# Will this change to a Trainium2 kernel pass its check?

The kernel runs 3 model parts in a row (dino, conformer, roberta) on the 8 cores of one Trainium2 chip. It is written with Tile and Bass and kept as a source tree under src/, which a build step joins into one file. The check builds it, runs it in the instruction-level simulator with the race detector on, and compares the outputs with a reference. The source before the change passes.

## The change

~~~diff
--- a/src/roberta/ffn.py
+++ b/src/roberta/ffn.py
@@ -16,14 +16,15 @@
         k, w = self.k, self.k.w[self.layer, "w_up"]
         w_of = lambda kk, j: w(kk, P * chunks[j], P)
         return Columns(self.nc, dst, per, w_of, lambda kk: k.y_T[:, kk, half(X)], KD)
-    def up_first(self, X):
+    def up_first(self, X, part):
         k = self.k
-        self._begin()
-        for b in range(4):
-            self.ps["up", X, b] = k.bank([P, 4, P])
-        dst = [self.ps["up", X, c // 4][:, c % 4, :] for c in range(KF)]
-        self.hidden = self._hidden(X, dst, range(KF), 4)
-        k.last_pe = self.hidden.by_k(*range(4))
+        if not part:
+            self._begin()
+            for b in range(4):
+                self.ps["up", X, b] = k.bank([P, 4, P])
+            dst = [self.ps["up", X, c // 4][:, c % 4, :] for c in range(KF)]
+            self.hidden = self._hidden(X, dst, range(KF), 4)
+        k.last_pe = self.hidden.by_k(2 * part, 2 * part + 1)
     def up_second(self, X, b):
         self.k.last_pe = self.hidden.rest(range(4, KD), range(4 * b, 4 * b + 4))
     def gelu_four(self, X, b, i):
--- a/src/roberta/guard.py
+++ b/src/roberta/guard.py
@@ -55,33 +55,38 @@
         order = k.banks.free
         k.banks.free = order[::-1]
         with tc.If(self.flag[X] > 0):
-            heads = k.areas["acts"].tile([P, KF, T], BF16, "hT")
-            keys, queries = (heads[0:DH, H * i : H * (i + 1), :] for i in range(2))
-            for what, to, tokens in ((KEYS, keys, slice(0, T)), (QUERIES, queries, half(X))):
-                for par in range(2):
-                    rows = self.sources[what][DH * par : DH * (par + 1), :, tokens]
-                    nc.vector.tensor_copy(to[:, par::2, tokens], rows)
-            s, turned, out = k.bank([P, T]), k.bank([P, KO, P], BF16), k.bank([P, DH])
+            sums, turned = k.bank([P, 512]), k.bank([P, KO, P], BF16)
+            s, out = sums[:, 0:T], sums[:, T : T + DH]
             tile = lambda name, *shape: k.areas["small"].tile([P, *shape], BF16, f"x_{name}", bufs=1)[:]
-            prob, probT, mix = tile("prob", T), tile("probT", 2, P), tile("mix", H, DH)
-            with tc.For_i(0, H) as h:
-                of_head = lambda x: x[:, bass.ds(h, 1), :].rearrange("p o t -> p (o t)")
-                nc.tensor.matmul(s[:], of_head(queries)[:, half(X)], of_head(keys), start=True, stop=True)
-                soft = RowSoftmax(nc, k.areas["small"], s[:], scale=SCALE)
-                soft.find_max()
-                soft.exp(prob)
-                turn_tiles(nc, lambda kc: turned[:, kc, :], lambda kc: prob[:, half(kc)], k.consts.ident[:], range(2))
-                nc.vector.tensor_copy(probT, turned[:, 0:2, :])
-                v_of = lambda kc: v[:, kc, bass.ds(h, 1), 0:DH].rearrange("p o e -> p (o e)")
-                accumulate(nc, out[:], lambda kc: probT[:, kc, :], v_of, range(2))
-                soft.invert()
-                nc.vector.tensor_scalar_mul(of_head(mix), out[:], soft.inverse[:])
+            prob, probT, mix, queries = tile("prob", T), tile("probT", 2, P), tile("mix", H, DH), tile("queries", H, P)
+            self._by_head(queries[0:DH], QUERIES, slice(0, 4), half(X))
+            for g in range(2):
+                keys = k.areas["probs"].tile([P, 2, 2, 2, P], BF16, "pT")
+                keys = keys[0:DH].rearrange("p a b c t -> p (a b) (c t)")
+                self._by_head(keys, KEYS, slice(2 * g, 2 * g + 2), slice(0, T))
+                with tc.For_i(0, 4) as i:
+                    of_head = lambda x, h: x[:, bass.ds(h, 1), :].rearrange("p o t -> p (o t)")
+                    h = i + 4 * g
+                    nc.tensor.matmul(s, of_head(queries[0:DH], h), of_head(keys, i), start=True, stop=True)
+                    soft = RowSoftmax(nc, k.areas["small"], s, scale=SCALE)
+                    soft.find_max()
+                    soft.exp(prob)
+                    turn_tiles(nc, lambda kc: turned[:, kc, :], lambda kc: prob[:, half(kc)], k.consts.ident[:], range(2))
+                    nc.vector.tensor_copy(probT, turned[:, 0:2, :])
+                    v_of = lambda kc: of_head(v[:, kc, :, 0:DH], h)
+                    accumulate(nc, out, lambda kc: probT[:, kc, :], v_of, range(2))
+                    soft.invert()
+                    nc.vector.tensor_scalar_mul(of_head(mix, h), out, soft.inverse[:])
             rows = mix.rearrange("p h e -> p (h e)")
             chunk = lambda c: rows[:, P * c : P * (c + 1)]
             turn_tiles(nc, lambda c: turned[:, c, :], chunk, k.consts.ident[:], range(KO))
             for c in range(KO):
                 add_bias(nc, mixT[:, c, :], turned[:, c, :], bias_of(c), False)
-            for t in (s, turned, out):
+            for t in (sums, turned):
                 k.release(t)
         k.banks.free = order
+    def _by_head(self, to, what, chunks, tokens):
+        for par in range(2):
+            rows = self.sources[what][DH * par : DH * (par + 1), chunks, tokens]
+            self.nc.vector.tensor_copy(to[:, par::2, :], rows)
 
--- a/src/roberta/plan.py
+++ b/src/roberta/plan.py
@@ -8,7 +8,7 @@
     Area("x_in", 4),
     Area("keep", 49),
     Area("raw", 8),
-    Area("small", 11, whole=True, bufs=2),
+    Area("small", 13, whole=True, bufs=2),
     Area("acts", 12),
     Area("probs", 4, bufs=2),
     Area("z", 4, bufs=2),
--- a/src/roberta/stages.py
+++ b/src/roberta/stages.py
@@ -11,7 +11,7 @@
     PVA0 DA0 STB0 PB0 z1 flA PVA1 DA1 xTA0 xcA0@a STB1 PB1 z1 flB xTA1 xcA1 z1 exA OA10 OA11 uA1@a OA0 OA1 uA0@a
     RB1 RB0 PVB0 DB0 PVB1 DB1 z1 xTB0 xcB0@a z1 xTB1 xcB1@a z1 exB aA1
     norm_columns OB10 OB11 gelu uB1@a OB0 OB1 uB0@a aA0 w16@v gA nA0 z3@A1 z3@A0 tA0 nA1 tA1 eA4@a tA2 eA0 eA6
-    eA1 eA7 eA2 eA3 upA eA5@a yA0 yA1 yA2 geA4 geA5 geA6 geA0 geA1 geA7 yA3 geA12 geA8 geA9 geA2 geA3 geA13
+    eA1 eA7 eA2 eA3 upA0 upA1 eA5@a yA0 yA1 yA2 geA4 geA5 geA6 geA0 geA1 geA7 yA3 geA12 geA8 geA9 geA2 geA3 geA13
     geA10 geA14 geA15 geA11
 """
 ATTENTION = """
@@ -19,9 +19,9 @@
     KA3 ftB2 frB@p feB5@a KeA1@a feB0 feB1 VB0 feB2 feB3 feB6 feB7 KB2 KB3 VeA KB0 KB1 QeA1 KeB1 KeA0@a KeB0@a
     VB1 skA sqA nkA nqA VB2 skB nkB fiA STA0 gaA deA PA0 STA1 PA1 VB3 VeB RA0 RA1
     PVA0 DA0 QB0 flA PVA1 DA1 QB1 QeB0@a xTA0 xcA0@a QB2 xTA1 xcA1 QB3 QeB1@a exA OA0 sqB OA1 uA0@a nqB OA10 fiB gaB OA11 deB
-    uA1 STB0 PB0 STB1 PB1 RB1 RB0 PVB0 DB0 z1 flB PVB1 DB1 aA0 {after_A} xTB0 xcB0@a z1 xTB1 xcB1@a z1 exB aA1 gA@p
-    OB10 OB11 gelu uB1@a OB0 OB1 nA0 nA1 tA0 tA1 tA2 eA0 uB0 eA1 eA6 eA2 eA7 eA4@a eA5@a eA3 upA
-    yA0 geA0 geA1 geA2 geA3 yA1 geA4 yA2 geA8 geA9 geA5 geA10 yA3 geA11 geA6 geA7 geA12 geA13 geA14 geA15
+    uA1 STB0 PB0 STB1 PB1 RB1 RB0 PVB0 z1 flB PVB1 z1 aA0 {after_A} aA1 gA@p DB0 nA0 nA1 tA0 eA0 eA1 xTB0 xcB0@a tA1
+    eA4@a eA5@a tA2 eA6 eA7 eA2 eA3 upA0 DB1 xTB1 xcB1@a gelu upA1 exB OB10 OB11 uB1@a OB0 OB1 uB0 yA0 geA0 geA1 geA2 geA3
+    yA1 geA4 yA2 geA8 geA9 geA5 geA10 yA3 geA11 geA6 geA7 geA12 geA13 geA14 geA15
 """
 def ffn(k, steps, layer, store):
     if layer == 0:
--- a/src/roberta/steps.py
+++ b/src/roberta/steps.py
@@ -73,7 +73,7 @@
             "R": lambda: att.o_residual(X, n),
             "O": lambda: att.o_mm(X, n // 10, n % 10),
             "u": lambda: att.o_send(X, n, on_act),
-            "up": lambda: ffn.up_first(X),
+            "up": lambda: ffn.up_first(X, n),
             "y": lambda: ffn.up_second(X, n),
             "ge": lambda: ffn.gelu_four(X, *divmod(n, 4)),
             "dn": lambda: ffn.down_mm(X, n // 10, range(4 * (n % 10), 4 * (n % 10) + 4)),
~~~

## Review

The diff moves the guard's fallback keys from an "acts" tile named hT to "probs" tiles named pT, and packs s and out into one bank. This look asks what stands around the changed hunk of src/roberta/guard.py: which flag, sources and banks the branch uses.

~~~text
$ cat -n src/roberta/guard.py | sed -n '1,80p'
1	import concourse.bass as bass
2	from src.common.matmul import accumulate, add_bias, turn_tiles
3	from src.common.names import ALU, AXIS, BF16, F32, I32, P
4	from src.common.softmax import RowSoftmax
5	from src.roberta.config import DH, H, KF, KO, T, half
6	SAFE_SCORE = 60.0
7	SCALE = 0.125
8	SAFE_NORM = SAFE_SCORE / SCALE
9	KEYS, QUERIES = range(2)
10	def place(k):
11	    nc, keep = k.nc, k.areas["keep"]
12	    k.head_rows = keep.tile([P, 2], BF16, "head_rows")
13	    nc.vector.memset(k.head_rows[:], 0.0)
14	    for par in range(2):
15	        nc.vector.memset(k.head_rows[DH * par : DH * (par + 1), par : par + 1], 1.0)
16	class Guard:
17	    def __init__(self, k, qT, kT):
18	        self.k, self.nc, self.sources = k, k.nc, (kT, qT)
19	        small = lambda name, X, dtype=F32, rows=P: k.areas["small"].tile([rows, 1], dtype, f"{name}{X}")
20	        self.top, self.scale = ([small(name, X) for X in range(2)] for name in ("top", "scale"))
21	        self.too_large = [small("too_large", X, BF16) for X in range(2)]
22	        self.unsafe = [small("unsafe", X, I32, 1) for X in range(2)]
23	        self.squares, self.bank, self.flag = {}, None, {}
24	    def square(self, what, X):
25	        proof = int((what, X) == (QUERIES, 1))
26	        if proof not in self.squares:
27	            tile = self.k.areas["acts"].tile([P, KF, T], BF16, "hT")
28	            self.squares[proof] = tile[:, 0:8, :].rearrange("p (w c) t -> p w c t", w=2)
29	        x, to = self.sources[what][:, :, half(X)], self.squares[proof][:, what, :, half(X)]
30	        self.nc.vector.tensor_tensor(out=to, in0=x, in1=x, op=ALU.mult)
31	    def norms(self, what, X):
32	        if self.bank is None:
33	            self.bank, self.n = self.k.bank([P, 512]), 0
34	        squares = self.squares[int((what, X) == (QUERIES, 1))]
35	        for c in range(4):
36	            out = self.bank[:, self.n : self.n + 2]
37	            self.n += 2
38	            self.k.mm(out, squares[:, what, c, half(X)], self.k.head_rows[:], True, True)
39	    def find(self, X):
40	        self.nc.vector.reduce_max(out=self.top[X][:], in_=self.bank[:, 0 : self.n], axis=AXIS.X)
41	        others = self.top[0][:] if X else 0.0
42	        self.nc.vector.tensor_scalar(self.too_large[X][:], self.top[X][:], others, SAFE_NORM, ALU.max, ALU.is_gt)
43	    def gather(self, X):
44	        self.k.mm(self.bank[:, 64:65], self.k.consts.ones[:], self.too_large[X][:], True, True)
45	    def decide(self, X):
46	        found, tensor_scalar = self.bank[:, 64:65], self.nc.vector.tensor_scalar
47	        tensor_scalar(self.scale[X][:], found, 0.5, SCALE, ALU.is_le, ALU.mult)
48	        tensor_scalar(self.unsafe[X][:], found[0:1], 0.5, None, ALU.is_gt)
49	        self.k.release(self.bank)
50	        self.bank = None
51	    def load_flag(self, X):
52	        self.flag[X] = self.nc.values_load(self.unsafe[X][:], min_val=0, max_val=1)
53	    def exact(self, X, v, mixT, bias_of):
54	        k, nc, tc = self.k, self.nc, self.k.tc
55	        order = k.banks.free
56	        k.banks.free = order[::-1]
57	        with tc.If(self.flag[X] > 0):
58	            heads = k.areas["acts"].tile([P, KF, T], BF16, "hT")
59	            keys, queries = (heads[0:DH, H * i : H * (i + 1), :] for i in range(2))
60	            for what, to, tokens in ((KEYS, keys, slice(0, T)), (QUERIES, queries, half(X))):
61	                for par in range(2):
62	                    rows = self.sources[what][DH * par : DH * (par + 1), :, tokens]
63	                    nc.vector.tensor_copy(to[:, par::2, tokens], rows)
64	            s, turned, out = k.bank([P, T]), k.bank([P, KO, P], BF16), k.bank([P, DH])
65	            tile = lambda name, *shape: k.areas["small"].tile([P, *shape], BF16, f"x_{name}", bufs=1)[:]
66	            prob, probT, mix = tile("prob", T), tile("probT", 2, P), tile("mix", H, DH)
67	            with tc.For_i(0, H) as h:
68	                of_head = lambda x: x[:, bass.ds(h, 1), :].rearrange("p o t -> p (o t)")
69	                nc.tensor.matmul(s[:], of_head(queries)[:, half(X)], of_head(keys), start=True, stop=True)
70	                soft = RowSoftmax(nc, k.areas["small"], s[:], scale=SCALE)
71	                soft.find_max()
72	                soft.exp(prob)
73	                turn_tiles(nc, lambda kc: turned[:, kc, :], lambda kc: prob[:, half(kc)], k.consts.ident[:], range(2))
74	                nc.vector.tensor_copy(probT, turned[:, 0:2, :])
75	                v_of = lambda kc: v[:, kc, bass.ds(h, 1), 0:DH].rearrange("p o e -> p (o e)")
76	                accumulate(nc, out[:], lambda kc: probT[:, kc, :], v_of, range(2))
77	                soft.invert()
78	                nc.vector.tensor_scalar_mul(of_head(mix), out[:], soft.inverse[:])
79	            rows = mix.rearrange("p h e -> p (h e)")
80	            chunk = lambda c: rows[:, P * c : P * (c + 1)]
~~~

The branch ran on an acts tile hT and three banks; square in lines 24-30 also takes an hT from acts. The diff allocates pT from probs and four x_ tiles from small. This look asks where pT, hT and the probs and small areas are used in src/, and where Area is defined.

~~~text
$ grep -rnE '"pT"|"hT"|areas\["(probs|acts|small)"\]|class Area|class Arena|Area\(|areas =|def bank|def release' src
src/dino/plan.py:9:    Area("keep", 13, whole=True),
src/dino/plan.py:10:    Area("x_in", 23),
src/dino/plan.py:11:    Area("ln1", 14),
src/dino/plan.py:12:    Area("attention", 74),
src/dino/plan.py:13:    Area("exps", 12),
src/dino/plan.py:14:    Area("exact", 22),
src/dino/plan.py:15:    Area("mlp", 48),
src/dino/plan.py:16:    Area("ln2", 6),
src/dino/plan.py:17:    Area("gates", 4, bufs=3),
src/dino/plan.py:18:    Area("down", 1, bufs=3),
src/dino/plan.py:19:    Area("turned_ps", banks=2),
src/dino/plan.py:20:    Area("qk_ps", banks=6, bufs=2),
src/dino/plan.py:21:    Area("attention_ps", banks=8),
src/dino/plan.py:22:    Area("mlp_ps", banks=8),
src/dino/plan.py:23:    Area("down_ps", banks=5, bufs=5),
src/dino/plan.py:24:    Area("rows_ps", banks=2, bufs=2),
src/common/arena.py:48:class Arena:
src/common/arena.py:55:class Area:
src/common/arena.py:104:    def bank(self, shape, dtype=F32, n=1):
src/common/arena.py:113:    def release(self, t):
src/common/matmul.py:13:def bank_slices(tiles, n, per):
src/common/program.py:14:        self.consts = Constants(self.nc, self.arena.areas("program", Area("constants", 3, whole=True))["constants"])
src/roberta/norm.py:11:        self.moments = Moments(k.prog, k.areas["small"], 3, EPS)
src/roberta/start.py:25:        k.last_pe = k.vec.make(i, ps[:], k.consts.ident, k.areas["small"])
src/roberta/guard.py:19:        small = lambda name, X, dtype=F32, rows=P: k.areas["small"].tile([rows, 1], dtype, f"{name}{X}")
src/roberta/guard.py:27:            tile = self.k.areas["acts"].tile([P, KF, T], BF16, "hT")
src/roberta/guard.py:58:            heads = k.areas["acts"].tile([P, KF, T], BF16, "hT")
src/roberta/guard.py:65:            tile = lambda name, *shape: k.areas["small"].tile([P, *shape], BF16, f"x_{name}", bufs=1)[:]
src/roberta/guard.py:70:                soft = RowSoftmax(nc, k.areas["small"], s[:], scale=SCALE)
src/roberta/plan.py:8:    Area("x_in", 4),
src/roberta/plan.py:9:    Area("keep", 49),
src/roberta/plan.py:10:    Area("raw", 8),
src/roberta/plan.py:11:    Area("small", 11, whole=True, bufs=2),
src/roberta/plan.py:12:    Area("acts", 12),
src/roberta/plan.py:13:    Area("probs", 4, bufs=2),
src/roberta/plan.py:14:    Area("z", 4, bufs=2),
src/roberta/plan.py:15:    Area("zn", 4, bufs=2),
src/roberta/plan.py:16:    Area("residuals", 6, bufs=3),
src/roberta/plan.py:39:        vectors = [load.on(self.nc.scalar) for load in self.vec.loads(self.areas["small"])]
src/roberta/plan.py:71:    def bank(self, shape, dtype=F32, n=1):
(59 lines in all)
~~~

The listing put Area at src/common/arena.py line 55 and Arena at 48, and the roberta plan gives small 11, acts 12 and probs 4 with bufs 2; it did not show a writer of the probs tile pT. This look asks how a tile of an area is placed, what whole and bufs mean, and how bank and release hand out PSUM.

~~~text
$ cat -n src/common/arena.py | sed -n '40,119p'
40	    def give(self, at):
41	        n, _ = self.taken.pop(at)
42	        self.space.give(at, n)
43	    def map(self):
44	        return "\n".join(f"  {at:6d} {n:6d} {who}" for at, (n, who) in sorted(self.taken.items()))
45	    def place(self, at, shape, dtype, name, bufs=1, tag=None):
46	        self.tags += 1
47	        return self.pool.tile(shape, dtype, name=name, tag=tag or f"{name}.{self.tags}", bufs=bufs, offset=at)
48	class Arena:
49	    def __init__(self, tc, stack):
50	        size = free_sbuf_bytes_per_partition(tc) // GRAIN * GRAIN
51	        self.sbuf = Memory(stack.enter_context(tc.sbuf_pool(name="sbuf", bufs=1)), size, GRAIN)
52	        self.psum = Memory(stack.enter_context(tc.psum_pool(name="psum", bufs=1)), BANK * BANKS, BANK)
53	    def areas(self, layer, *areas):
54	        return {a.name: Lease(self.psum if a.banks else self.sbuf, layer, a) for a in areas}
55	class Area:
56	    def __init__(self, name, kib=0, banks=0, whole=False, bufs=1):
57	        self.name, self.banks, self.whole, self.bufs = name, banks, whole, bufs
58	        self.size = BANK * banks or 1024 * kib
59	class Ring:
60	    def __init__(self, at, size, bufs, tag):
61	        self.at, self.size, self.bufs, self.tag = at, size, bufs, tag
62	class Lease:
63	    def __init__(self, memory, layer, area):
64	        self.memory, self.area, self.name = memory, area, f"{layer} {area.name}"
65	        self.rings, self.used, self.at = {}, 0, None
66	    def tile(self, shape, dtype, name, tag=None, bufs=None):
67	        tag, bufs = tag or name, bufs or self.area.bufs
68	        if tag not in self.rings:
69	            size = self.memory.grains(bytes_of(shape, dtype))
70	            self.memory.tags += 1
71	            self.rings[tag] = Ring(self._take(size * bufs, tag), size, bufs, f"{self.name}.{tag}.{self.memory.tags}")
72	        ring = self.rings[tag]
73	        assert bytes_of(shape, dtype) <= ring.size, f"{name}: larger than the first tile of {ring.tag}"
74	        return self.memory.place(ring.at, shape, dtype, name, ring.bufs, ring.tag)
75	    def _take(self, n, tag):
76	        self.used += n
77	        if self.used > self.area.size:
78	            raise MemoryError(f"{self.name}: {self.used} bytes with {tag}, its plan says {self.area.size}")
79	        if not self.area.whole:
80	            return self.memory.take(n, f"{self.name}.{tag}")
81	        if self.at is None:
82	            self.at = self.memory.take(self.area.size, self.name)
83	        return self.at + self.used - n
84	    def end(self, *tags):
85	        if self.area.whole:
86	            assert not tags, "it ends as a whole"
87	            self.memory.give(self.at)
88	            self.rings, self.used, self.at = {}, 0, None
89	            return
90	        for tag in tags or list(self.rings):
91	            ring = self.rings.pop(tag)
92	            self.used -= ring.size * ring.bufs
93	            self.memory.give(ring.at)
94	    def __enter__(self):
95	        return self
96	    def __exit__(self, kind, *_):
97	        if kind is None:
98	            self.end()
99	class BankQueue:
100	    def __init__(self, psum):
101	        self.psum, self.at = psum, psum.take(BANK * BANKS, "banks")
102	        self.free = list(range(BANKS))
103	        self.held = {}
104	    def bank(self, shape, dtype=F32, n=1):
105	        free = self.free
106	        starts = [b for b in free if n == 1 or (b % 2 == 0 and b + 1 in free)]
107	        first = min(starts, key=lambda b: max(free.index(b + i) for i in range(n)))
108	        for i in range(n):
109	            free.remove(first + i)
110	        t = self.psum.place(self.at + BANK * first, shape, dtype, f"b{first}")
111	        self.held[id(t)] = (t, range(first, first + n))
112	        return t
113	    def release(self, t):
114	        self.free.extend(self.held.pop(id(t))[1])
115	    def order(self):
116	        ((_, (held,)),) = self.held.values()
117	        self.free.sort(key=lambda b: (b // 2 != held // 2, b))
118	    def end(self):
119	        assert not self.held
~~~

The earlier grep showed the roberta areas at src/roberta/plan.py lines 8 to 16 and a second bank method at line 71 of that file. This look asks which areas the roberta plan opens.

~~~text
$ cat -n src/roberta/plan.py | sed -n '1,80p'
1	from src.common.arena import Area
2	from src.common.names import BF16, F32, P
3	from src.common.program import Layer
4	from src.common.stream import weight
5	from src.common.vectors import ColumnBlocks, PoolVectors
6	from src.roberta.config import D, H, KD, NL, T, VP
7	AREAS = (
8	    Area("x_in", 4),
9	    Area("keep", 49),
10	    Area("raw", 8),
11	    Area("small", 11, whole=True, bufs=2),
12	    Area("acts", 12),
13	    Area("probs", 4, bufs=2),
14	    Area("z", 4, bufs=2),
15	    Area("zn", 4, bufs=2),
16	    Area("residuals", 6, bufs=3),
17	)
18	WEIGHTS = {
19	    "w_k": (2, 16, True), "w_q": (2, 16, True), "w_v": (2, 4, True),
20	    "w_o": (1, 4, False), "w_up": (1, 32, False), "w_down": (1, 4, False),
21	}
22	VECTOR_BLOCKS = ((("b_q", "b_k", "b_v", "b_up"), P), (("g_a", "b_a"), P), (("g_m", "b_m"), 2 * P))
23	PLACES = ((64, 0), (96, 32))
24	class Roberta(Layer):
25	    def __init__(self, prog, ins, out):
26	        super().__init__(prog, "roberta", AREAS, ins, out)
27	        self.x_in = self.areas["x_in"].tile([P, 2, D], BF16, "x_in")
28	        self.u, self.res, self.fin, self.x_ps, self.rows, self.counted = {}, {}, {}, {}, {}, {}
29	        self.last_pe = self.last_sum = None
30	        self.plan_loads()
31	    def plan_loads(self):
32	        self.w = {}
33	        for layer in range(NL):
34	            for name, (per, reads, packed) in WEIGHTS.items():
35	                if name == "w_down" and layer == NL - 1:
36	                    reads += 1
37	                self.w[layer, name] = weight(f"{name}{layer}", self.ins[name][layer, :, :], per, packed, reads)
38	        self.vec = ColumnBlocks(self.nc, self.ins, *VECTOR_BLOCKS)
39	        vectors = [load.on(self.nc.scalar) for load in self.vec.loads(self.areas["small"])]
40	        self.stream.plan(*vectors, *self.w.values())
41	    def place(self):
42	        keep = self.areas["keep"]
43	        self.x_T, self.y_T = (keep.tile([P, KD, T], BF16, n) for n in ("x_T", "y_T"))
44	        self.v_tiles = [keep.tile([P, 2, H, VP], BF16, f"v{i}") for i in range(2)]
45	        self.recv = [keep.tile([P, D], BF16, f"recv{i}") for i in range(4)]
46	        for X in range(2):
47	            self.u[0, X] = self.u[1, X] = keep.tile([P, D], BF16, f"u{X}")
48	    def bias(self, name, layer, c, n=1):
49	        return self.vec(name, layer * self.vec.block_of(name).count(name) // NL + c, n)
50	    def affine(self, site, layer, kk):
51	        return tuple(self.vec(name, layer * KD + kk) for name in (("g_a", "b_a"), ("g_m", "b_m"))[site])
52	    def load_rows(self):
53	        ins, raw = self.ins, PoolVectors(self.nc, self.areas["raw"], 4, D)
54	        self.raw = raw
55	        raw.load(0, 3, ins["b_o"][0:1, :])
56	        for names, places in zip((("g_a", "b_a"), ("g_m", "b_m")), PLACES):
57	            for name, p in zip(names, places):
58	                raw.load(p, 0, ins[name][:, :])
59	        self.bo_row = self.areas["z"].tile([P, D], BF16, "bo_row", tag="z")
60	        raw.spread(self.bo_row[:], 0, 3)
61	        raw.load(PLACES[0][1], 0, ins["b_down"][:, :], add=True)
62	        raw.load(PLACES[1][1], 0, ins["b_o"][1:NL, :], add=True)
63	    def spread_rows(self):
64	        for layer in range(NL):
65	            for site in range(2):
66	                tiles = [self.areas["keep"].tile([P, D], BF16, f"row_{what}{site}{layer}") for what in "gs"]
67	                for t, p in zip(tiles, PLACES[site]):
68	                    self.raw.spread(t[:], p, layer)
69	                self.rows[site, layer] = tiles
70	        self.areas["raw"].end()
71	    def bank(self, shape, dtype=F32, n=1):
72	        return self.banks.bank(shape, dtype, n)
73	    def release(self, t):
74	        self.banks.release(t)
75	    def mm(self, out, lhsT, rhs, start, stop, **kwargs):
76	        self.last_pe = self.nc.tensor.matmul(out, lhsT=lhsT, rhs=rhs, start=start, stop=stop, **kwargs)
77	        return self.last_pe
78	    def transpose(self, out, in_):
79	        self.last_pe = self.nc.tensor.transpose(out, in_, self.consts.ident[:])
80	        return self.last_pe
~~~

src/common/arena.py lines 66-74 answer placement: a tag owns one ring of bufs slots, refused by an assert if a later tile is larger than the first, and the tag carries the slot reuse. Guard.exact in the diff takes pT with probs. This look asks in src/roberta/attention.py who else writes, reads and still holds probs tiles.

~~~text
$ cat -n src/roberta/attention.py | sed -n '30,109p'
30	        w_of = lambda kk, j: w(kk, P * (2 * groups[0] + j), P)
31	        return Columns(self.nc, dst, 2, w_of, lambda kk: k.x_T[:, kk, half(X)], KD)
32	    def qk_mm(self, name, X, c):
33	        g, i = divmod(c, 2)
34	        if i == 0:
35	            self.sums[name, X, g] = self._qk_sums(name, X, g)
36	        self.k.last_pe = self.sums[name, X, g].whole(i)
37	    def qk_by_k(self, name, X, q):
38	        if q == 0:
39	            self.sums[name, X] = self._qk_sums(name, X, 0, 1)
40	        self.k.last_pe = self.sums[name, X].by_k(2 * q, 2 * q + 1)
41	    def qk_evac(self, name, X, g, on_act):
42	        k, ps, bias = self.k, self.ps[name, X, g], {"w_q": "b_q", "w_k": "b_k"}[name]
43	        dst = self.qT if name == "w_q" else self.kT
44	        cs = slice(2 * g, 2 * g + 2)
45	        if name == "w_q" and self.layer == 0:
46	            at = dst[:].rearrange("p c (x t) -> p c x t", t=P)[:, cs, swapped(k, X), :].rearrange("p c o t -> p c (o t)")
47	            both = spread_inner(k.bias(bias, self.layer, 2 * g, 2), P)
48	            self.nc.vector.tensor_tensor(out=at, in0=ps[:], in1=both, op=ALU.add)
49	        elif on_act:
50	            for i in range(2):
51	                c = 2 * g + i
52	                add_bias(self.nc, dst[:, c, half(X)], ps[:, i, :], k.bias(bias, self.layer, c), True)
53	        else:
54	            both = spread_inner(k.bias(bias, self.layer, 2 * g, 2), P)
55	            self.nc.vector.tensor_tensor(out=dst[:, cs, half(X)], in0=ps[:], in1=both, op=ALU.add)
56	        k.release(ps)
57	    def probs_mm(self, X, g):
58	        k = self.k
59	        st = self.ps["st", X, g] = k.bank([P, 2, 2, 2, P], n=2)
60	        for pair in range(2):
61	            c = 2 * g + pair
62	            for kc in range(2):
63	                for par in range(2):
64	                    rows = slice(64 * par, 64 * (par + 1))
65	                    keys, queries = self.kT[rows, c, half(kc)], self.qT[rows, c, half(X)]
66	                    k.mm(st[:, par, pair, kc, :], keys, queries, True, True)
67	    def probs_exp(self, X, g):
68	        k, st = self.k, self.ps["st", X, g]
69	        p = self.pT[X, g] = k.areas["probs"].tile([P, 2, 2, 2, P], BF16, "pT")
70	        flat = lambda t: t[:].rearrange("p a b c q -> p (a b c q)")
71	        self.nc.scalar.activation(out=flat(p), in_=flat(st), func=ACTF.Exp, scale=self.guard.scale[X][:])
72	        k.release(st)
73	    def values(self, X, g):
74	        k = self.k
75	        ps = self.ps["pv", X, g] = k.bank([P, 4, VP])
76	        for i in range(4):
77	            pair, par = divmod(i, 2)
78	            for kc in range(2):
79	                v = self.v[:, kc, 4 * g + i, 0 : DH + 1]
80	                k.mm(ps[:, i, 0 : DH + 1], self.pT[X, g][:, par, pair, kc, :], v, kc == 0, kc == 1)
81	    def divide(self, X, g):
82	        k, ps = self.k, self.ps["pv", X, g]
83	        mix = self.mix[X, g] = k.areas["small"].tile([P, 256], BF16, "mix")
84	        rec = k.areas["small"].tile([P, 4], ps.dtype, "rec")
85	        self.nc.vector.reciprocal(rec[:], ps[:, :, DH])
86	        divide(self.nc, mix[:].rearrange("p (h e) -> p h e", h=4), ps[:, :, 0:DH], rec[:])
87	        k.release(ps)
88	    def mix_T(self, X, g):
89	        k = self.k
90	        if X not in self.mixT:
91	            self.mixT[X] = k.areas["small"].tile([P, KO, P], BF16, "mixT")
92	        ps = self.ps["xT", X, g] = k.bank([P, 2, P], BF16)
93	        for j in range(2):
94	            k.transpose(ps[:, j, :], self.mix[X, g][:, P * j : P * (j + 1)])
95	    def mix_T_evac(self, X, g, on_act):
96	        k, ps = self.k, self.ps["xT", X, g]
97	        for j in range(2):
98	            c = 2 * g + j
99	            add_bias(self.nc, self.mixT[X][:, c, :], ps[:, j, :], k.bias("b_v", self.layer, c), on_act)
100	        k.release(ps)
101	    def exact(self, X):
102	        self.guard.exact(X, self.v, self.mixT[X], lambda c: self.k.bias("b_v", self.layer, c))
103	    def o_residual(self, X, ch):
104	        k = self.k
105	        ps = self.ps["o", X, ch] = k.bank([P, 512])
106	        k.last_pe = add_rows(self.nc, ps[:], k.consts.half_ident[:], k.res[0, X][:, col(ch)], first=True)
107	    def o_mm(self, X, ch, g):
108	        k, ps, w = self.k, self.ps["o", X, ch], self.k.w[self.layer, "w_o"]
109	        for kk in (2 * g, 2 * g + 1):
~~~

src/roberta/attention.py line 69 answers: probs_exp takes the same pT tag, and values reads pT[X, g] at line 80. Open hazards: exact taking slots still to be read by PVB0 and PVB1, deferred divides holding mixes and banks, small overflowing 13 KiB, up accumulation split by other PE work. This look asks for the step orders in src/roberta/stages.py.

~~~text
$ cat -n src/roberta/stages.py | sed -n '1,60p'
1	from src.common.arena import BankQueue
2	from src.common.home import HOME_SENT
3	from src.common.names import ALU
4	from src.roberta.config import NL
5	from src.roberta.steps import Steps
6	from src.roberta.traffic import open_block
7	FIRST = """
8	    TA0 cA0@a kA0 TA1 cA1@a qA0 kA1 TA2 cA2@a qA1 kA2 TA3 cA3@a columns qA2 kA3 qA3 KeA0@a KeA1@a QeA0 QeA1
9	    VA0 VA1 TB0 cB0 TB1 cB1@a TB2 cB2 TB3 cB3@a skA VA2 VA3 VeA@a rsA kB0 kB1 kB2 kB3 nkA KeB0@a KeB1@a rsB qB0 qB1
10	    qB2 qB3 QeB1 QeB0 skB VB0 nkB VB1 sqA nqA VB2 fiA STA0 gaA deA PA0 STA1 PA1 VB3 VeB sqB RA0 RA1 nqB fiB gaB deB
11	    PVA0 DA0 STB0 PB0 z1 flA PVA1 DA1 xTA0 xcA0@a STB1 PB1 z1 flB xTA1 xcA1 z1 exA OA10 OA11 uA1@a OA0 OA1 uA0@a
12	    RB1 RB0 PVB0 DB0 PVB1 DB1 z1 xTB0 xcB0@a z1 xTB1 xcB1@a z1 exB aA1
13	    norm_columns OB10 OB11 gelu uB1@a OB0 OB1 uB0@a aA0 w16@v gA nA0 z3@A1 z3@A0 tA0 nA1 tA1 eA4@a tA2 eA0 eA6
14	    eA1 eA7 eA2 eA3 upA eA5@a yA0 yA1 yA2 geA4 geA5 geA6 geA0 geA1 geA7 yA3 geA12 geA8 geA9 geA2 geA3 geA13
15	    geA10 geA14 geA15 geA11
16	"""
17	ATTENTION = """
18	    fuB1 VA0 QA2 QA0 KA2 VA1 KA0 VA2 QA1 KA1 QA3 QeA0@a faB0 faB1 {after_B} fgB@p fnB0 ftB0 fnB1 VA3 ftB1 feB4@a
19	    KA3 ftB2 frB@p feB5@a KeA1@a feB0 feB1 VB0 feB2 feB3 feB6 feB7 KB2 KB3 VeA KB0 KB1 QeA1 KeB1 KeA0@a KeB0@a
20	    VB1 skA sqA nkA nqA VB2 skB nkB fiA STA0 gaA deA PA0 STA1 PA1 VB3 VeB RA0 RA1
21	    PVA0 DA0 QB0 flA PVA1 DA1 QB1 QeB0@a xTA0 xcA0@a QB2 xTA1 xcA1 QB3 QeB1@a exA OA0 sqB OA1 uA0@a nqB OA10 fiB gaB OA11 deB
22	    uA1 STB0 PB0 STB1 PB1 RB1 RB0 PVB0 DB0 z1 flB PVB1 DB1 aA0 {after_A} xTB0 xcB0@a z1 xTB1 xcB1@a z1 exB aA1 gA@p
23	    OB10 OB11 gelu uB1@a OB0 OB1 nA0 nA1 tA0 tA1 tA2 eA0 uB0 eA1 eA6 eA2 eA7 eA4@a eA5@a eA3 upA
24	    yA0 geA0 geA1 geA2 geA3 yA1 geA4 yA2 geA8 geA9 geA5 geA10 yA3 geA11 geA6 geA7 geA12 geA13 geA14 geA15
25	"""
26	def ffn(k, steps, layer, store):
27	    if layer == 0:
28	        k.areas["x_in"].end()
29	        scratch = k.consts.scratch[:, 0:1]
30	        k.nc.gpsimd.tensor_tensor(out=scratch, in0=scratch, in1=scratch, op=ALU.add)
31	    steps("w10 rA aB0 aB1 gB nB0 nB1" if layer == 0 else "w14 rA aB0 aB1 gB@p nB0 nB1")
32	    steps("DNA0 DNA1 tB0 eB0 eB1 eB2 eB3 tB1 tB2 eB4 eB5 eB6 eB7 DNA2")
33	    steps.ffn.up(1, range(0, 2))
34	    steps("DNA3 fuA0 fuA1 rB")
35	    steps.ffn.up(1, range(2, 4))
36	    steps("w6")
37	    if layer == 0:
38	        store(4)
39	    steps.ffn.up_pipeline(1, range(4, 9))
40	    steps("faA0 faA1 fgA@p fnA0 fnA1 frA@p")
41	    steps.ffn.up(1, range(9, 10))
42	    steps.ffn.up_pipeline(1, range(10, 15))
43	    steps.ffn.up(1, range(15, 16))
44	    steps("exp dnB0 dnB1 dnB2 dnB3 fuB0 ftA0 feA0 feA1 feA2 feA3 ftA1 ftA2 feA4@a feA5@a feA6@a feA7@a")
45	    steps("dnB10 dnB11 dnB12 dnB13")
46	def last_ffn(k, steps, store):
47	    steps("rA aB0 aB1 gB@p nB0 nB1")
48	    steps("dnA0 dnA1 dnA2 dnA3 fuA0 tB0 eB0 eB1 eB2 eB3 tB1 tB2 eB4 eB5 eB6 eB7")
49	    steps("dnA10 dnA11 dnA12 dnA13 fuA1 rB faA0 faA1 fgA@p")
50	    store(8, k.last_pe)
51	    steps.norm(1, 0).finish_half()
52	    steps.ffn.up(1, range(0, 1))
53	    steps.ffn.up_pipeline(1, range(1, 15))
54	    steps.ffn.up(1, range(15, 16))
55	    steps("exp_ln dnB0 dnB1 dnB2 dnB3 fuB0 dnB20 dnB21 dnB22 dnB23 fuB2 faB0 dnB30 dnB31 dnB32 dnB33 fuB3 faB2 faB3")
56	    steps("fgB@x")
57	    steps.norm(1, 1).finish_half()
58	def layers(k, store):
59	    k.banks = BankQueue(k.arena.psum)
60	    open_block(k)
~~~

src/roberta/attention.py line 69 showed that probs_exp takes each pT and line 80 that values reads it; the diff of src/roberta/steps.py names steps by short tokens. This look asks which tokens call probs_exp, values and exact.

~~~text
$ cat -n src/roberta/steps.py | sed -n '28,100p'
28	        if token == "exp_ln":
29	            return k.prog.preload_exp_ln()
30	        if token in ("columns", "norm_columns"):
31	            return make_columns(k, *((0,) if token == "columns" else (1, 2)))
32	        if weights := re.fullmatch(r"w(\d+)(@v)?", token):
33	            behind = k.last_sum if weights.group(2) else k.last_pe
34	            return k.stream.run_kib(256 * int(weights.group(1)), behind=behind, depth=BRISK)
35	        if throwaway := re.fullmatch(r"z(\d+)(?:@(f?)([AB])(\d))?", token):
36	            n, site, half_name, ch = throwaway.groups()
37	            return k.warm(int(n), k.counted[site == "f", "AB".index(half_name), int(ch)] if half_name else None)
38	        token, _, engine = token.partition("@")
39	        on_act = engine == "a"
40	        kind, half_name, index = re.fullmatch(r"([A-Za-z]+?)([AB])(\d*)", token).groups()
41	        X, n = "AB".index(half_name), int(index or 0)
42	        if kind in ("a", "g", "n", "t", "e", "r", "fa", "fg", "fn", "ft", "fe", "fr"):
43	            site = int(kind[0] == "f")
44	            owner = self.ffn_side() if site else self
45	            return self.norm_step(owner.norm(site, X), site, kind[-1], n, on_act, engine)
46	        return {
47	            "T": lambda: turn_input(k, X, n),
48	            "c": lambda: read_input(k, X, n, on_act),
49	            "k": lambda: att.qk_by_k("w_k", X, n),
50	            "q": lambda: att.qk_by_k("w_q", X, n),
51	            "rs": lambda: start_residual(k, X),
52	            "V": lambda: att.v_mm(X, (2 * n, 2 * n + 1)),
53	            "Ve": lambda: att.v_evac(X, on_act),
54	            "K": lambda: att.qk_mm("w_k", X, n),
55	            "Q": lambda: att.qk_mm("w_q", X, n),
56	            "Ke": lambda: att.qk_evac("w_k", X, n, on_act),
57	            "Qe": lambda: att.qk_evac("w_q", X, n, on_act),
58	            "sk": lambda: att.guard.square(KEYS, X),
59	            "sq": lambda: att.guard.square(QUERIES, X),
60	            "nk": lambda: att.guard.norms(KEYS, X),
61	            "nq": lambda: att.guard.norms(QUERIES, X),
62	            "fi": lambda: att.guard.find(X),
63	            "ga": lambda: att.guard.gather(X),
64	            "de": lambda: att.guard.decide(X),
65	            "fl": lambda: att.guard.load_flag(X),
66	            "ex": lambda: att.exact(X),
67	            "ST": lambda: att.probs_mm(X, n),
68	            "P": lambda: att.probs_exp(X, n),
69	            "PV": lambda: att.values(X, n),
70	            "D": lambda: att.divide(X, n),
71	            "xT": lambda: att.mix_T(X, n),
72	            "xc": lambda: att.mix_T_evac(X, n, on_act),
73	            "R": lambda: att.o_residual(X, n),
74	            "O": lambda: att.o_mm(X, n // 10, n % 10),
75	            "u": lambda: att.o_send(X, n, on_act),
76	            "up": lambda: ffn.up_first(X),
77	            "y": lambda: ffn.up_second(X, n),
78	            "ge": lambda: ffn.gelu_four(X, *divmod(n, 4)),
79	            "dn": lambda: ffn.down_mm(X, n // 10, range(4 * (n % 10), 4 * (n % 10) + 4)),
80	            "DN": lambda: ffn.down_both(X, range(4 * n, 4 * n + 4)),
81	            "fu": lambda: self.ffn_side().ffn.down_send(X, n),
82	        }[kind]()
83	    def norm_step(self, norm, site, kind, n, on_act, engine):
84	        k = self.k
85	        if kind == "e":
86	            return norm.evacuate(n, on_act)
87	        if kind == "r":
88	            return norm.residual(k.nc.gpsimd if engine == "p" else k.nc.vector)
89	        return {
90	            "a": lambda: norm.add(n),
91	            "g": lambda: norm.finish({"p": POW, "x": EXP}.get(engine, NEWTON)),
92	            "n": lambda: norm.normalize(n),
93	            "t": lambda: norm.transpose(n),
94	        }[kind]()
~~~

src/common/arena.py line 47 places each ring tile with pool.tile under a tag, a count of bufs and an offset. What Tile does when a slot is taken again while its former tile has later readers is undecided. This look asks what the docs say of that release and the wait on it.

~~~text
$ grep -rnE '(release|dead|stale|slot|rotat|evict|overwrit).*(tile|buf|pool|wait|tag)' docs
(library or docs, not printed)
~~~

src/roberta/stages.py line 11 lists PB0 and PB1 before exA and line 12 lists PVB0 and PVB1 after it, so exA's two pT tiles follow two unread probabilities; steps.py lines 66-69 match the tokens. The docs listing pointed to docs/trainium-docs/programming-models/02-tile.md lines 33-91. Do offset slots wait for later readers there?

~~~text
$ cat -n docs/trainium-docs/programming-models/02-tile.md | sed -n '26,72p'
(library or docs, not printed)
~~~

The earlier docs grep put slot allocation in docs/trainium-docs/programming-models/02-tile.md lines 224 and 246-247, where a release depends on every accessor; whether an If can be passed by later instructions was not shown. This look asks what that page says of cycles, deadlocks and control-flow blocks for such a release.

~~~text
$ grep -rnE '[Dd]eadlock|cycle of|tc\.If|control flow|program order|after it is released|released tile' docs/trainium-docs/programming-models/02-tile.md
(library or docs, not printed)
~~~

docs/trainium-docs/programming-models/02-tile.md line 48 makes the first write of an offset tile wait for the last use of tiles written earlier on its bytes, and line 206, on manual_schedule regions, reports a deadlock where a pool slot that an instruction needs is freed only further on by the same engine. Whether blocks can be passed was not shown. This look asks where src/ fixes that order and which schedule is installed.

~~~text
$ grep -rnE 'manual_schedule|priority|TileContext|reuse_waits|tile_critical|tc\.block|add_manual_dep|declare_no_dep' src
src/dino/attention.py:86:    with k.tc.tile_critical(name="attention", done=done):
src/schedule.py:24:        with tc.manual_schedule():
src/common/stream.py:80:        with self.tc.tile_critical(name=load.name, done={(sem, 16 * len(copies)): [load.tile]}) as section:
src/common/order.py:4:    tc.add_manual_dep(raw(later), raw(earlier).name, info, reason=reason)
src/common/order.py:6:    tc.declare_no_dep(raw(later), raw(earlier), reason=reason)
src/common/order.py:57:    with layer.tc.tile_critical(name=name, done=done):
src/conformer/mlp.py:47:        with c.tc.tile_critical(name=f"{self.name}_down", done=done):
~~~

The listing shows tc.manual_schedule at src/schedule.py line 24 and no other place in src/; it did not show what runs under it. The tensor engine's order of exA against PVB0 hangs on that. This look asks whether the roberta layer is emitted inside that block and in which order.

~~~text
$ cat -n src/schedule.py | sed -n '1,50p'
1	import contextlib
2	from src.common.names import BF16, P
3	from src.common.program import Program
4	from src.common.stream import BRISK, EASY, STEADY
5	from src.conformer.attention import attention
6	from src.conformer.conv import convolution
7	from src.conformer.mlp_1 import Start, mlp_1
8	from src.conformer.mlp_2 import mlp_2
9	from src.conformer.plan import Conformer
10	from src.conformer.traffic import load_x, open_early, open_late
11	from src.dino.attention import attend
12	from src.dino.down import mlp_down
13	from src.dino.gate_up import rest_of_hidden
14	from src.dino.ln2 import oproj_ln2_gate_up
15	from src.dino.plan import Dino
16	from src.dino.start import ln1_and_qk
17	from src.dino.traffic import open_attention, open_mlp
18	from src.roberta.plan import Roberta
19	from src.roberta.stages import layers
20	from src.roberta.start import prepare
21	def run(tc, ins, outs):
22	    with contextlib.ExitStack() as stack:
23	        schedule = Schedule(Program(tc, stack), ins, outs)
24	        with tc.manual_schedule():
25	            schedule.run_dino()
26	            schedule.run_conformer()
27	            schedule.run_roberta()
28	class Schedule:
29	    def __init__(self, prog, ins, outs):
30	        self.prog, self.ins, self.outs = prog, ins, outs
31	        self.stream, self.backlog = prog.stream, prog.backlog
32	    def run_dino(self):
33	        k = self.dino = Dino(self.prog, self.ins[0], self.outs[0])
34	        k.place_attention()
35	        open_attention(k)
36	        ln1_and_qk(k)
37	        attend(k)
38	        k.place_mlp()
39	        open_mlp(k)
40	        oproj_ln2_gate_up(k)
41	        rest_of_hidden(k)
42	        self.conformer = Conformer(self.prog, self.ins[1], self.outs[1], self.dino.home)
43	        self.conformer.place()
44	        self.conformer.make_constants()
45	        self.stream.upto(self.conformer.f1up, depth=EASY)
46	        self.start = Start(self.conformer)
47	        mlp_down(k, self.beside_down, self.start.turn)
48	    def beside_down(self, i):
49	        if i == 8:
50	            load_x(self.conformer)
~~~

src/schedule.py lines 24-27 answer the question: run_roberta runs inside manual_schedule, called without engines, so each engine keeps the written order. In FIRST, exA stands between PB0/PB1 and PVB0/PVB1. Slots: 2048 bytes each, two in the 4 KiB area, both held by B. Whether the build confirms the cycle also remains open.

## Verdict

1. The change moves exact's keys from the acts tile hT to two pT tiles in probs, moves queries to small, packs scores and output into one bank, splits up_first and reorders ATTENTION.
2. Before, exact took no probs slot; PVB0 and PVB1 could follow exA freely.
3. Now exact shares the tag pT with probs_exp (attention.py line 69). arena.py lines 66-74 give that tag one ring, and plan.py line 13 gives it two slots.
4. ATTENTION: exA stands after PVA1 and before PB0; exB stands after PVB1. The slots are free there, which closes that order.
5. FIRST, stages.py lines 11-12: PB0 and PB1 precede exA; values reads both in PVB0 and PVB1 after it (attention.py line 80). exA's first keys copy must wait for PVB0. schedule.py lines 24-27 fix the written order on each engine, so PVB0's matmuls stand behind exA's matmul, which needs those keys. This is a cycle, an order that cannot run. It weighs most and fires.
6. small: queries adds 8 heads x 128 tokens x 2 bytes = 2048 bytes, and the area grows by 2 KiB, so its own limit holds. Whether SBUF as a whole has those 2 KiB was not read and stays open.
7. Banks under the later divides and the earlier upA0 were not counted through norm's code; open. The accumulation split of up_first is likewise open. Both weigh less than step 5.

Forecast: deadlock.

## The check

~~~text
tile_stack_dino_conformer_roberta_b.py: 49 modules, 3616 lines
E   concourse.bass_interp.DeadlockException: Deadlock detected!
E   Tile pT_19241 (needed by I-19232, BassTileConditionalBlock from src/roberta/guard.py:57) is waiting for a slot of tag 'roberta probs.pT.729' of pool 'sbuf' (bufs=2); all of that tag's slots are held by pT_19161, pT_19207.
E   If the tiles on a line above must be live at the same time, raise bufs= for their tag or give some of them another tag.
E   If tiles on the same bytes must be live at the same time, give one of them other bytes, for example with offset= or a larger ring window.
Core 0 deadlocked waiting for tile slot pT_19241 (space=SB, bytes=262144, tag=Some("roberta probs.pT.729_sbuf_95")) in I-19232
(cores stuck: [0]; every core's waits and its program are in check.log)
1 failed
~~~

## Finding the cause

The build stops on the forecast deadlock: the If of guard.py line 57 waits for pT_19241 while pT_19161 and pT_19207 hold both slots. This look asks in check.log which instructions name these tiles and that If.

~~~text
$ grep -rnE 'pT_19161|pT_19207|pT_19241|I-19232' check.log
3:Core 0, ins I-19313, InstMatmult from src/roberta/plan.py:76 deadlocked waiting for instruction I-19232, BassTileConditionalBlock from src/roberta/guard.py:57 to start in instruction I-19313
11:Core 0, ins I-19317, InstTensorCopy from src/common/matmul.py:42 deadlocked waiting for instruction I-19232, BassTileConditionalBlock from src/roberta/guard.py:57 to start in instruction I-19317
13:Core 0, ins I-19318, BassTileSwitchBlock from src/common/exchange.py:50 deadlocked waiting for instruction I-19232, BassTileConditionalBlock from src/roberta/guard.py:57 to start in instruction I-19318
309:Core 0, ins I-19598, InstReciprocal from src/roberta/attention.py:85 deadlocked waiting for instruction I-19232, BassTileConditionalBlock from src/roberta/guard.py:57 to start in instruction I-19598
380:Core 0, ins I-19630, BassTileConditionalBlock from src/roberta/guard.py:57 deadlocked waiting for instruction I-19232, BassTileConditionalBlock from src/roberta/guard.py:57 to start in instruction I-19630
33989:Core 0 deadlocked waiting for tile slot pT_19241 (space=SB, bytes=262144, tag=Some("roberta probs.pT.729_sbuf_95")) in instruction I-19232
47005:I-19242: DVE TensorCopy deps=[I-19035,I-18960,I-94,I-19034,I-18959] no_sync_deps=[I-19240,I-19208] out=[sym_ap(pT_19241)] in=[sym_ap(kT_18862)]  layer=timed_kernel
47006:I-19243: DVE TensorCopy deps=[I-19035,I-18960,I-94,I-19034,I-18959] no_sync_deps=[I-19208,I-19242] out=[sym_ap(pT_19241)] in=[sym_ap(kT_18862)]  layer=timed_kernel
47007:I-19244:  PL TileLoopBlock deps=[I-97,I-94,I-19242,I-19239,I-16427,I-19243,I-202,I-19122,I-19240,I-18992] no_sync_deps=[I-1885,I-13083,I-1882,I-13080,I-1857,I-1854,I-1884,I-13082,I-1881,I-1856,I-13084,I-1883,I-13081,I-1858,I-1855] engines=(<EngineType.Pool: 'Pool'>, <EngineType.Activation: 'Activation'>, <EngineT
47010:I-19276:  PL TileLoopBlock deps=[I-19264,I-19275,I-19272,I-19239,I-18992,I-202,I-19266,I-19263,I-19274,I-97,I-94,I-19268,I-19265,I-16427,I-19240,I-19122,I-19267] no_sync_deps=[I-19245,I-19270,I-1885,I-13083,I-1882,I-13080,I-1857,I-19247,I-1854,I-19244,I-1884,I-13082,I-1881,I-19249,I-19260,I-19246,I-1856,I-13084,I
47025:I-29107:  SP TileRelease deps=[I-19243,I-19256,I-19242] name=pT_19241  layer=timed_kernel
47038:I-19256:  PE Matmult deps=[I-97,I-19240,I-94,I-19242,I-19239,I-19243] no_sync_deps=[I-19251,I-19253,I-19255,I-19231,I-19252,I-19254] out=[sym_ap(b0_19233)] in=[sym_ap(pT_19241), sym_ap(x_queries_19238)] start_tensor_calc=True stop_tensor_calc=True tile_size=(64, 128) tile_position=(0, 0)  layer=timed_kernel
56394:E   Tile pT_19241 (needed by I-19232, BassTileConditionalBlock from src/roberta/guard.py:57) is waiting for a slot of tag 'roberta probs.pT.729' of pool 'sbuf' (bufs=2); all of that tag's slots are held by pT_19161, pT_19207.
~~~

stages.py lines 11-12 put exA between PB0, PB1 and PVB0, PVB1 in FIRST. If values and divide of half B move ahead of exA, their banks and mix slots must be free there. This look asks where src/roberta takes and releases banks and what warm uses.

~~~text
$ grep -rnE 'def warm|k\.bank\(|self\.bank\(|release\(|banks\.order|\.warm\(|areas\["acts"\]|def start_residual|def _begin' src/roberta
src/roberta/stages.py:68:            k.banks.order()
src/roberta/norm.py:26:                k.prog, self.zn, self.moments, lambda n: k.bank([P, n * P], BF16), lambda kk: dst[:, kk, half(self.X)],
src/roberta/start.py:14:    ps = k.x_ps[X, g] = k.bank([P, 2, P], BF16)
src/roberta/start.py:19:    k.release(k.x_ps[X, g])
src/roberta/start.py:24:        ps = k.bank([P, 2 * P], BF16)
src/roberta/start.py:26:        k.release(ps)
src/roberta/start.py:27:def start_residual(k, X):
src/roberta/guard.py:27:            tile = self.k.areas["acts"].tile([P, KF, T], BF16, "hT")
src/roberta/guard.py:33:            self.bank, self.n = self.k.bank([P, 512]), 0
src/roberta/guard.py:49:        self.k.release(self.bank)
src/roberta/guard.py:58:            sums, turned = k.bank([P, 512]), k.bank([P, KO, P], BF16)
src/roberta/guard.py:86:                k.release(t)
src/roberta/plan.py:73:    def release(self, t):
src/roberta/plan.py:74:        self.banks.release(t)
src/roberta/plan.py:81:    def warm(self, n, behind=None):
src/roberta/plan.py:82:        ps = self.bank([P, 512])
src/roberta/plan.py:83:        self.last_pe = self.prog.warm(n, ps[:], behind)
src/roberta/plan.py:84:        self.release(ps)
src/roberta/steps.py:37:            return k.warm(int(n), k.counted[site == "f", "AB".index(half_name), int(ch)] if half_name else None)
src/roberta/attention.py:11:        self.qT, self.kT = (k.areas["acts"].tile([P, 4, T], BF16, n) for n in ("qT", "kT"))
src/roberta/attention.py:18:            self.ps["v", X] = k.bank([P, DL])
src/roberta/attention.py:24:        self.k.release(ps)
src/roberta/attention.py:28:            self.ps[name, X, g] = k.bank([P, 2, P])
src/roberta/attention.py:56:        k.release(ps)
src/roberta/attention.py:59:        st = self.ps["st", X, g] = k.bank([P, 2, 2, 2, P], n=2)
src/roberta/attention.py:72:        k.release(st)
src/roberta/attention.py:75:        ps = self.ps["pv", X, g] = k.bank([P, 4, VP])
src/roberta/attention.py:87:        k.release(ps)
src/roberta/attention.py:92:        ps = self.ps["xT", X, g] = k.bank([P, 2, P], BF16)
src/roberta/attention.py:100:        k.release(ps)
src/roberta/attention.py:105:        ps = self.ps["o", X, ch] = k.bank([P, 512])
src/roberta/attention.py:114:        k.release(ps)
src/roberta/ffn.py:11:    def _begin(self):
src/roberta/ffn.py:14:            self.hT = self.k.areas["acts"].tile([P, KF, T], BF16, "hT")
src/roberta/ffn.py:24:                self.ps["up", X, b] = k.bank([P, 4, P])
src/roberta/ffn.py:34:            k.release(ps)
src/roberta/ffn.py:41:            ps = k.bank([P, P])
src/roberta/ffn.py:44:            k.release(ps)
src/roberta/ffn.py:47:        ps = [k.bank([P, P]) for _ in range(nb)]
src/roberta/ffn.py:55:            k.release(t)
(42 lines in all)
~~~

check.log answers in part: pT_19241 is exact's keys tile, copied from kT inside the If of guard.py line 57; a reciprocal of attention.py line 85 waits behind that If. The owners of pT_19161 and pT_19207 follow from FIRST's order. This patch asks whether reading half B's probabilities before exA cures the cycle.

The message names pT_19241, which check.log shows being copied from kT inside the If of guard.py line 57, waiting for a slot of the tag pT; plan.py line 13 gives two. In FIRST (stages.py lines 11-12) PB0 and PB1 take both slots (attention.py line 69), exA comes next, and values reads them only in PVB0 and PVB1 (attention.py line 80) after exA. manual_schedule (schedule.py line 24) keeps that order on each engine, so the If waits for matmuls that wait for the If. The change set it off by taking exact's keys from probs instead of hT. In ATTENTION exA already preceded PB0 and exB already followed PVB0 and PVB1, but FIRST's exA was left between half B's exponentials and their readers.

~~~diff
--- a/src/roberta/stages.py
+++ b/src/roberta/stages.py
@@ -8,8 +8,8 @@
     TA0 cA0@a kA0 TA1 cA1@a qA0 kA1 TA2 cA2@a qA1 kA2 TA3 cA3@a columns qA2 kA3 qA3 KeA0@a KeA1@a QeA0 QeA1
     VA0 VA1 TB0 cB0 TB1 cB1@a TB2 cB2 TB3 cB3@a skA VA2 VA3 VeA@a rsA kB0 kB1 kB2 kB3 nkA KeB0@a KeB1@a rsB qB0 qB1
     qB2 qB3 QeB1 QeB0 skB VB0 nkB VB1 sqA nqA VB2 fiA STA0 gaA deA PA0 STA1 PA1 VB3 VeB sqB RA0 RA1 nqB fiB gaB deB
-    PVA0 DA0 STB0 PB0 z1 flA PVA1 DA1 xTA0 xcA0@a STB1 PB1 z1 flB xTA1 xcA1 z1 exA OA10 OA11 uA1@a OA0 OA1 uA0@a
-    RB1 RB0 PVB0 DB0 PVB1 DB1 z1 xTB0 xcB0@a z1 xTB1 xcB1@a z1 exB aA1
+    PVA0 DA0 STB0 PB0 z1 flA PVA1 DA1 xTA0 xcA0@a STB1 PB1 z1 flB xTA1 xcA1 PVB0 DB0 PVB1 DB1 z1 exA OA10 OA11 uA1@a OA0 OA1 uA0@a
+    RB1 RB0 z1 xTB0 xcB0@a z1 xTB1 xcB1@a z1 exB aA1
     norm_columns OB10 OB11 gelu uB1@a OB0 OB1 uB0@a aA0 w16@v gA nA0 z3@A1 z3@A0 tA0 nA1 tA1 eA4@a tA2 eA0 eA6
     eA1 eA7 eA2 eA3 upA0 upA1 eA5@a yA0 yA1 yA2 geA4 geA5 geA6 geA0 geA1 geA7 yA3 geA12 geA8 geA9 geA2 geA3 geA13
     geA10 geA14 geA15 geA11
~~~

The build should get past the slot wait, since both probability tiles of half B have their last reader ahead of exA, and the check likely passes. The remaining doubt is the moved ATTENTION order, which no run has yet exercised beyond this build error.

~~~text
tile_stack_dino_conformer_roberta_b.py: 49 modules, 3616 lines
Relative error of output 0 in the simulator: 2.993e-03
Relative error of output 1 in the simulator: 4.664e-03
Relative error of output 2 in the simulator: 7.110e-03
1 passed
~~~

## Why

Guard.exact in src/roberta/guard.py now takes its keys as pT tiles from probs, under the two-slot tag of probs_exp. In FIRST of src/roberta/stages.py, PB0 and PB1 take pT tiles before exA, while PVB0 and PVB1, which read them, come after it. The build stopped in Tile's scheduler: the If at guard.py line 57 waited for a slot while pT_19161 and pT_19207 held both, and a matmul from plan.py line 76 waited for that If. That the holders belong to half B follows from the step order; no printed line names their owner. With PVB0 DB0 PVB1 DB1 moved ahead of exA, the sole later edit, the check passed.

In these runs, exact taking pT tiles between half B's probs_exp and values deadlocked; without pT tiles, or after the values of every probability already taken in that layer, it held.

Read before the verdict: src/roberta/guard.py:1-80, src/common/arena.py:40-119, src/roberta/plan.py:1-80, src/roberta/attention.py:30-109, src/roberta/stages.py:1-60, src/roberta/steps.py:28-100, docs/trainium-docs/programming-models/02-tile.md:26-72, src/schedule.py:1-50.
